# Will this change to a Trainium2 kernel pass its check?

The kernel runs 3 model parts in a row (swinl, vae, smol135) on the 8 cores of one Trainium2 chip. It is written with Tile and Bass and kept as a source tree under src/, which a build step joins into one file. The check builds it, runs it in the instruction-level simulator with the race detector on, and compares the outputs with a reference. The source before the change passes.

## The change

~~~diff
--- a/src/schedule.py
+++ b/src/schedule.py
@@ -93,22 +93,33 @@
 def finish(k):
     for _, rank in exchange.arms(k.pool):
         k.pool.wait_ge(k.sem("sent"), mixx.sent(rank) + 6 * 16 + 4 * 8)
-    out.arrived(k)
-    vout.arrived(k)
+def store(tc, *pairs):
+    tc.no_sync_barrier()
+    for arm in tc.SwitchCoreId([mybir.EngineType.SP], n=128):
+        if arm.logical % 8 == 0:
+            for out, src in pairs:
+                tc.nc.sync.dma_start(out, src)
+    tc.no_sync_barrier()
+FIRST_ONLY = {f"smol.{n}" for n in ("i2", "sign", "cosin")}
+FIRST_TOO = FIRST_ONLY | {
+    f"smol.{n}" for n in ("kc", "vc", "w_qk", "w_v", "w_o", "w_gu", "w_dn", "onesf", "maskL", "maskR", "diag", "sel", "rot", "xo", "q2")
+}
+SECOND_TOO = {"vae.y1", "vae.identf", "vae.junk", "ident", "vecs", "mhalf"}
 def run(tc, ins, outs):
     k = Ctx(tc, ins, outs)
-    nc = tc.nc
-    stage0 = nc.dram_tensor("y0_stage", [1280, 768], BF)
-    stage1 = nc.dram_tensor("y1_stage", [768, 512], BF)
-    with tc.tile_critical():
+    stage0 = tc.nc.dram_tensor("y0_stage", [1280, 768], BF)
+    stage1 = tc.nc.dram_tensor("y1_stage", [768, 512], BF)
+    first = [ap for name, ap in k.t.items() if not name.startswith("smol.") or name in FIRST_TOO] + k.bank
+    second = [ap for name, ap in k.t.items() if name.startswith("smol.") and name not in FIRST_ONLY or name in SECOND_TOO] + k.bank
+    with tc.tile_critical(done={(k.sem("vout.y1_act"), 1): first, (k.sem("vout.y1_dve"), 1): first}):
         load(k)
         swinl(k)
         vae(k, stage0, stage1)
+        out.arrived(k)
+    store(tc, (outs[0][:, :], stage0[:, :]))
+    with tc.tile_critical(done={(k.sem("y2.act"), 1): second, (k.sem("y2.dve"), 1): second}):
         smol135(k)
         finish(k)
-    for arm in tc.SwitchCoreId([mybir.EngineType.SP], n=128):
-        if arm.logical % 8 == 0:
-            nc.sync.dma_start(outs[2][:, :], k.t["smol.y2"][:16])
-            nc.sync.dma_start(outs[1][:, :], stage1[:, :])
-            nc.sync.dma_start(outs[0][:, :], stage0[:, :])
+        vout.arrived(k)
+    store(tc, (outs[1][:, :], stage1[:, :]), (outs[2][:, :], k.t["smol.y2"][:16]))
 
--- a/src/smol135/ffn.py
+++ b/src/smol135/ffn.py
@@ -91,7 +91,7 @@
         exchange.send_all(k, [exchange.transfer(arm, 0, engines, [(rows, part)], k.sem("y2.in"))], k.sem("sent"))
 def total(k):
     t = k.t
-    ident, x4T, y2 = t["vae.identf"], t["smol.x4T"], t["smol.y2"][: c.TOK]
+    ident, x4T, y2, part = t["vae.identf"], t["smol.x4T"], t["smol.y2"][: c.TOK], t["smol.part"][: c.TOK]
     for _, rank in exchange.arms(k.pe):
         if rank:
             continue
@@ -109,11 +109,11 @@
             cols = slice(c.HALF * half, c.HALF * (half + 1))
             k.pe.matmul(k.bank[c.B_OUT[half]][: c.TOK, : c.HALF], t["smol.sel"], t["smol.parts"][:, cols], start=False, stop=True, skip_group_check=True).then_inc(k.sem("y2.pe"), 1)
     for _, rank in exchange.arms(k.act):
-        if rank == 0:
-            k.act.wait_ge(k.sem("y2.pe"), 1)
-            k.act.copy(y2[:, : c.HALF], k.bank[c.B_OUT[0]][: c.TOK, : c.HALF])
+        k.act.wait_ge(k.sem("sffn.part" if rank else "y2.pe"), 1)
+        src = k.bank[c.B_OUT[0]][: c.TOK, : c.HALF] if rank == 0 else part[:, : c.HALF]
+        k.act.copy(y2[:, : c.HALF], src).then_inc(k.sem("y2.act"), 1)
     for _, rank in exchange.arms(k.dve):
-        if rank == 0:
-            k.dve.wait_ge(k.sem("y2.pe"), 2)
-            k.dve.tensor_copy(y2[:, c.HALF :], k.bank[c.B_OUT[1]][: c.TOK, : c.HALF])
+        k.dve.wait_ge(*((k.sem("sffn.part_dve"), 1) if rank else (k.sem("y2.pe"), 2)))
+        src = k.bank[c.B_OUT[1]][: c.TOK, : c.HALF] if rank == 0 else part[:, c.HALF :]
+        k.dve.tensor_copy(y2[:, c.HALF :], src).then_inc(k.sem("y2.dve"), 1)
 
--- a/src/smol135/mix.py
+++ b/src/smol135/mix.py
@@ -7,8 +7,6 @@
     p = t["smol.p"].rearrange("p (n r) -> p n r", r=c.ROWS)
     out = k.bank[c.B_MIX][: c.ROWS, : 6 * c.HD]
     k.pe.wait_ge(*landed(k, c.L_V))
-    k.pe.wait_ge(k.sem("vout.y1_act"), 1)
-    k.pe.wait_ge(k.sem("vout.y1_dve"), 1)
     for n in range(c.NT):
         k.pe.wait_ge(k.sem("scores.p"), 1 if n < 12 else 2)
         k.pe.matmul(out, p[:, n], t["smol.vc"][:, :, n], start=n == 0, stop=False)
--- a/src/smol135/plan.py
+++ b/src/smol135/plan.py
@@ -44,7 +44,6 @@
         ("smol.x4T", [5, 16], F32, "sgather", "end"),
         ("smol.xg4", [5, 16], BF, "sffn", "sffn"),
         ("smol.sq4", [5, 16], F32, "sffn", "sffn"),
-        ("smol.ss4", [16], F32, "sffn", "sffn"),
         ("smol.rs4", [16], F32, "sffn", "sffn"),
         ("smol.gate", [2, 16], F32, "sffn", "sffn"),
         ("smol.up", [2, 16], F32, "sffn", "sffn"),
--- a/src/smol135/qkv.py
+++ b/src/smol135/qkv.py
@@ -11,7 +11,6 @@
     bank = k.bank16[c.B_X][:, : 4 * c.TOK].rearrange("p (k n) -> p k n", k=4)
     k.pe.wait_ge(k.sem("vattn.out"), 1)
     for kt in range(4):
-        k.pe.wait_ge(k.sem("vout.y1_act" if kt < 2 else "vout.y1_dve"), 1)
         last = k.pe.transpose(bank[:, kt], t["vae.y1"][rows, 128 * kt : 128 * (kt + 1)], t["ident"][rows, rows])
     last.then_inc(k.sem("sqkv.x"), 1)
     k.dve.wait_ge(k.sem("sqkv.x"), 1)
~~~

## Review

Nothing has been printed yet beyond the change itself, which splits one critical section into two with done maps and drops waits in mix.py and qkv.py. This read asks what src/schedule.py holds before the change: how the stages are ordered and what load does.

~~~text
$ cat -n src/schedule.py | sed -n '1,80p'
1	from concourse import mybir
2	from src.common import consts, exchange, stream
3	from src.common.ctx import Ctx
4	from src.common.dt import ACT, BF
5	from src.smol135 import ffn, mix, prep, scores
6	from src.smol135 import loads as smol_loads
7	from src.smol135 import qkv as smol_qkv
8	from src.swinl import attn, down, ln1, ln2, mixx, out, qkv, up, wo
9	from src.swinl import loads as swinl_loads
10	from src.vae import attend, conv, hand, query, vout
11	from src.vae import loads as vae_loads
12	def load(k):
13	    stream.issue(k, [*consts.loads(k, 0), *swinl_loads.value_bias(k)], k.act)
14	    swinl_loads.inputs(k)
15	    stream.issue(k, swinl_loads.attention(k))
16	    swinl_loads.own_rows(k)
17	    consts.clear(k)
18	    small = [*consts.loads(k, 1), *swinl_loads.rows(k), *vae_loads.rows(k)]
19	    k.sp.wait_ge(k.sem("consts.clear"), 1)
20	    for i, one in enumerate(swinl_loads.mlp(k)):
21	        stream.issue(k, [one, *small[6 * i : 6 * i + 6]])
22	    stream.issue(k, vae_loads.all_of(k))
23	    stream.issue(k, smol_loads.cache(k, "k"))
24	    stream.issue(k, smol_loads.attention(k, (k.sem("gn2.in"), 16)))
25	    stream.issue(k, smol_loads.cache(k, "v", (k.sem("x2r.in"), 16)))
26	    stream.issue(k, smol_loads.mlp(k))
27	def swinl(k):
28	    consts.make(k)
29	    consts.turn(k, 0, 7)
30	    ln1.run(k)
31	    qkv.prepare(k)
32	    hand.prepare(k)
33	    prep.constants(k)
34	    consts.residual_tiles(k)
35	    qkv.first(k)
36	    attn.run(k)
37	    mixx.send(k, "attn.mixed")
38	    hand.pads(k)
39	    consts.turn(k, 1, 5)
40	    wo.run(k)
41	    ln2.statistics(k)
42	    query.turn_weights(k)
43	    ln2.turn(k)
44	    up.run(k)
45	    conv.preload(k, ACT.Silu)
46	    down.matmuls(k, 0, 0, 0, 24)
47	    down.evacuate(k, 0, 0)
48	def vae(k, stage0, stage1):
49	    down.matmuls(k, 0, 1, 0, 8)
50	    hand.transposes(k)
51	    hand.exchange_edges(k)
52	    down.matmuls(k, 0, 1, 8, 24)
53	    down.evacuate(k, 0, 1)
54	    hand.edges(k)
55	    out.send(k, stage0, 0)
56	    down.matmuls(k, 1, 0, 0, 12)
57	    conv.first_norm(k)
58	    down.matmuls(k, 1, 0, 12, 18)
59	    conv.first(k)
60	    conv.exchange_stats(k)
61	    down.matmuls(k, 1, 0, 18, 24)
62	    down.evacuate(k, 1, 0)
63	    down.matmuls(k, 1, 1, 0, 24)
64	    down.evacuate(k, 1, 1)
65	    conv.second_norm(k)
66	    out.send(k, stage0, 1)
67	    conv.second(k)
68	    conv.residual(k)
69	    prep.rotation(k)
70	    for chunk in range(9):
71	        prep.turn_keys(k, chunk, chunk % 2, (k.sem("x2.dve"), 3))
72	    query.rows_of_x2(k)
73	    query.norm(k)
74	    query.project(k)
75	    attend.run(k)
76	    vout.run(k)
77	    vout.send(k, stage1)
78	def smol135(k):
79	    smol_qkv.tokens(k)
80	    smol_qkv.norm(k)
~~~

Lines 1 to 80 gave the stage order, with the calls of load at lines 13 to 26, some of them given waits on gn2.in or x2r.in, and vout.run and vout.send last in vae. It did not show finish or the end of smol135. This read asks what lines 78 to 125 of src/schedule.py hold: the smol135 order and the old finish and store.

~~~text
$ cat -n src/schedule.py | sed -n '78,125p'
78	def smol135(k):
79	    smol_qkv.tokens(k)
80	    smol_qkv.norm(k)
81	    smol_qkv.project(k)
82	    smol_qkv.rotate(k)
83	    scores.matmuls(k)
84	    smol_qkv.values(k)
85	    scores.softmax(k)
86	    mix.matmuls(k)
87	    conv.preload(k, ACT.Silu)
88	    ffn.project(k)
89	    ffn.norm(k)
90	    ffn.hidden(k)
91	    ffn.down(k)
92	    ffn.total(k)
93	def finish(k):
94	    for _, rank in exchange.arms(k.pool):
95	        k.pool.wait_ge(k.sem("sent"), mixx.sent(rank) + 6 * 16 + 4 * 8)
96	    out.arrived(k)
97	    vout.arrived(k)
98	def run(tc, ins, outs):
99	    k = Ctx(tc, ins, outs)
100	    nc = tc.nc
101	    stage0 = nc.dram_tensor("y0_stage", [1280, 768], BF)
102	    stage1 = nc.dram_tensor("y1_stage", [768, 512], BF)
103	    with tc.tile_critical():
104	        load(k)
105	        swinl(k)
106	        vae(k, stage0, stage1)
107	        smol135(k)
108	        finish(k)
109	    for arm in tc.SwitchCoreId([mybir.EngineType.SP], n=128):
110	        if arm.logical % 8 == 0:
111	            nc.sync.dma_start(outs[2][:, :], k.t["smol.y2"][:16])
112	            nc.sync.dma_start(outs[1][:, :], stage1[:, :])
113	            nc.sync.dma_start(outs[0][:, :], stage0[:, :])
~~~

The stage order is known, and smol.ss4 leaves the plan. This search asks who uses ss4 anywhere in src, and who sets or waits on vout.y1, y2.act, y2.dve, sffn.part, sent and smol.part.

~~~text
$ grep -rnE 'ss4|y1_act|y1_dve|y2\.|sffn\.part|"sent"|smol\.part"|smol\.y2|sem\("vout' src
src/swinl/mixx.py:29:            exchange.send_all(k, moves, k.sem("sent"))
src/swinl/out.py:9:        exchange.send_all(k, [move], k.sem("sent"))
src/vae/vout.py:16:        k.pe.transpose(bank, mix[: c.Q, 128 * kt : 128 * (kt + 1)], k.t["ident"][: c.Q, : c.Q]).then_inc(k.sem("vout.turned"), 1)
src/vae/vout.py:20:            k.act.wait_ge(k.sem("vout.turned"), 4)
src/vae/vout.py:23:            k.dve.wait_ge(k.sem("vout.turned"), 2)
src/vae/vout.py:47:                last.then_inc(k.sem("vout.pe"), 1)
src/vae/vout.py:48:    k.act.wait_ge(k.sem("vout.pe"), 1)
src/vae/vout.py:49:    k.act.copy(y1[: c.Q, :256], k.bank[c.B_RES[0]][: c.Q, :256]).then_inc(k.sem("vout.y1_act"), 1)
src/vae/vout.py:50:    k.dve.wait_ge(k.sem("vout.pe"), 2)
src/vae/vout.py:51:    k.dve.tensor_copy(y1[: c.Q, 256:], k.bank[c.B_RES[1]][: c.Q, :256]).then_inc(k.sem("vout.y1_dve"), 1)
src/vae/vout.py:57:        k.pool.wait_ge(k.sem("vout.y1_act"), 1)
src/vae/vout.py:58:        k.pool.wait_ge(k.sem("vout.y1_dve"), 1)
src/vae/vout.py:59:        exchange.send_all(k, [move], k.sem("sent"))
src/vae/query.py:40:    exchange.gather(k, t["vae.x2rows"][: c.OWN], t["vae.x2r"][: c.OWN], k.sem("x2r.in"), k.sem("sent"))
src/vae/hand.py:40:    exchange.gather(k, t["vae.all1"], mine, k.sem("hand.in"), k.sem("sent"))
src/vae/conv.py:47:    exchange.gather(k, k.t["vae.all2"], k.t["vae.mine2"], k.sem("gn2.in"), k.sem("sent"))
src/vae/conv.py:79:    exchange.gather(k, t["vae.all3"], mine, k.sem("gn3.in"), k.sem("sent"))
src/vae/conv.py:80:    exchange.gather(k, t["vae.x2T"], t["vae.x2b"].rearrange("p k n -> p (k n)"), k.sem("x2T.in"), k.sem("sent"))
src/schedule.py:95:        k.pool.wait_ge(k.sem("sent"), mixx.sent(rank) + 6 * 16 + 4 * 8)
src/schedule.py:111:            nc.sync.dma_start(outs[2][:, :], k.t["smol.y2"][:16])
src/smol135/mix.py:10:    k.pe.wait_ge(k.sem("vout.y1_act"), 1)
src/smol135/mix.py:11:    k.pe.wait_ge(k.sem("vout.y1_dve"), 1)
src/smol135/mix.py:37:        t["smol.mixrows"][: c.TOK], t["smol.m18"][: c.ROWS], remote_sem=k.sem("smix.in"), local_sem=k.sem("sent"),
src/smol135/plan.py:47:        ("smol.ss4", [16], F32, "sffn", "sffn"),
src/smol135/plan.py:53:        ("smol.part", [576], F32, "sffn", "end"),
src/smol135/plan.py:54:        ("smol.y2", [576], BF, "sffn", "end"),
src/smol135/ffn.py:73:    part = t["smol.part"][: c.TOK]
src/smol135/ffn.py:83:    k.act.copy(part[:, : c.HALF], k.bank[c.B_DN[0]][: c.TOK, : c.HALF]).then_inc(k.sem("sffn.part"), 1)
src/smol135/ffn.py:85:    k.dve.tensor_copy(part[:, c.HALF :], k.bank[c.B_DN[1]][: c.TOK, : c.HALF]).then_inc(k.sem("sffn.part_dve"), 1)
src/smol135/ffn.py:89:        k.pool.wait_ge(k.sem("sffn.part"), 1)
src/smol135/ffn.py:90:        k.pool.wait_ge(k.sem("sffn.part_dve"), 1)
src/smol135/ffn.py:91:        exchange.send_all(k, [exchange.transfer(arm, 0, engines, [(rows, part)], k.sem("y2.in"))], k.sem("sent"))
src/smol135/ffn.py:94:    ident, x4T, y2 = t["vae.identf"], t["smol.x4T"], t["smol.y2"][: c.TOK]
src/smol135/ffn.py:107:        k.pe.wait_ge(k.sem("y2.in"), 8 * 8)
src/smol135/ffn.py:110:            k.pe.matmul(k.bank[c.B_OUT[half]][: c.TOK, : c.HALF], t["smol.sel"], t["smol.parts"][:, cols], start=False, stop=True, skip_group_check=True).then_inc(k.sem("y2.pe"), 1)
src/smol135/ffn.py:113:            k.act.wait_ge(k.sem("y2.pe"), 1)
src/smol135/ffn.py:117:            k.dve.wait_ge(k.sem("y2.pe"), 2)
src/smol135/qkv.py:14:        k.pe.wait_ge(k.sem("vout.y1_act" if kt < 2 else "vout.y1_dve"), 1)
~~~

The search printed the string ss4 at plan.py line 47 alone, so no other line holds that string; y2.act and y2.dve occur nowhere before the change. The critical sections now carry a done map. This search asks where docs explain the done map of tile_critical.

~~~text
$ grep -rnE 'tile_critical|done=|no_sync_barrier' docs
(library or docs, not printed)
~~~

The search pointed to docs/trainium-docs/programming-models/02-tile.md, where lines 118 to 180 treat critical sections and done. A left-out tensor is a separate case at line 160. This read asks the exact rules at entry and exit with done, and which duties fall to the kernel.

~~~text
$ cat -n docs/trainium-docs/programming-models/02-tile.md | sed -n '116,182p'
(library or docs, not printed)
~~~

The page says that done= takes away the entry wait and the drain, but that the drains stay, with a warning, where done= omits a tensor which the context writes or which alloc_sbuf_tensor_at placed, or where the body has a sem_clear or dma_reset. Listed semaphores are counted until the context closes, and the body has to wait for any DMA whose semaphore is unlisted. Hazards: PE reading vae.y1 or reusing banks without the removed waits; stage1 stored before arrival; a false done value. This read asks how src/vae/vout.py turns, copies, sends and awaits y1.

~~~text
$ cat -n src/vae/vout.py | sed -n '1,75p'
1	from src.common import exchange
2	from src.common.consts import vec
3	from src.common.dt import ACT, ALU
4	from src.common.stream import landed
5	from src.vae import config as c
6	from src.vae.query import by_input
7	def run(k):
8	    t = k.t
9	    a, d = t["vae.a"][:, 2], t["vae.d"][:, 2]
10	    mix, mixT, mv, y1 = (t[f"vae.{n}"] for n in ("mix", "mixT", "mvT", "y1"))
11	    for kt in (0, 2, 1, 3):
12	        if kt < 2:
13	            k.pe.wait_ge(k.sem("vattn.exp"), 2)
14	        k.pe.wait_ge(k.sem("vattn.out" if kt < 2 else "vattn.out_dve"), 1)
15	        bank = k.bank16[c.B_MT[kt % 2]][:, 128 * (kt // 2) : 128 * (kt // 2) + c.Q]
16	        k.pe.transpose(bank, mix[: c.Q, 128 * kt : 128 * (kt + 1)], k.t["ident"][: c.Q, : c.Q]).then_inc(k.sem("vout.turned"), 1)
17	    for kt in range(c.KT):
18	        src = k.bank16[c.B_MT[kt % 2]][:, 128 * (kt // 2) : 128 * (kt // 2) + c.Q]
19	        if kt % 2:
20	            k.act.wait_ge(k.sem("vout.turned"), 4)
21	            k.act.activation(mixT[:, kt], src, ACT.Identity, bias=d[:, kt : kt + 1], scale=a[:, kt : kt + 1]).then_inc(k.sem("tiles.act"), 1)
22	        else:
23	            k.dve.wait_ge(k.sem("vout.turned"), 2)
24	            k.dve.tensor_scalar(mixT[:, kt], src, a[:, kt : kt + 1], d[:, kt : kt + 1], ALU.mult, ALU.add).then_inc(k.sem("tiles.dve"), 1)
25	    k.pe.wait_ge(*landed(k, c.L_V))
26	    by_input(k, t["vae.w_v"], mixT, c.B_V, c.MIXT)
27	    for co in range(c.KT):
28	        src = k.bank[c.B_V[co]][:, : c.Q]
29	        if co % 2:
30	            k.act.wait_ge(k.sem("tiles.pe"), 8 + co + 1)
31	            k.act.activation(mv[:, co], src, ACT.Identity, bias=vec(k, "vae_b_v", co)).then_inc(k.sem("tiles.act"), 1)
32	        else:
33	            k.dve.wait_ge(k.sem("tiles.pe"), 8 + co + 1)
34	            k.dve.tensor_scalar(mv[:, co], src, vec(k, "vae_b_v", co), None, ALU.add).then_inc(k.sem("tiles.dve"), 1)
35	    k.pe.wait_ge(*landed(k, c.L_O))
36	    k.pe.wait_ge(k.sem("x2r.act"), 2)
37	    for half in (0, 1):
38	        cols = slice(256 * half, 256 * half + 256)
39	        k.pe.matmul(k.bank[c.B_RES[half]][: c.Q, :256], t["ones"][0:1, : c.Q], t["vae.row_o"][0:1, cols], start=False, stop=False, skip_group_check=True)
40	    for co in range(c.KT):
41	        k.pe.wait_ge(k.sem("tiles.act" if co % 2 else "tiles.dve"), c.MVT + co // 2 + 1)
42	        for half in (0, 1):
43	            cols = slice(256 * half, 256 * half + 256)
44	            out = k.bank[c.B_RES[half]][: c.Q, :256]
45	            last = k.pe.matmul(out, mv[:, co], t["vae.w_o"][:, co, cols], start=False, stop=co == c.KT - 1, skip_group_check=True)
46	            if co == c.KT - 1:
47	                last.then_inc(k.sem("vout.pe"), 1)
48	    k.act.wait_ge(k.sem("vout.pe"), 1)
49	    k.act.copy(y1[: c.Q, :256], k.bank[c.B_RES[0]][: c.Q, :256]).then_inc(k.sem("vout.y1_act"), 1)
50	    k.dve.wait_ge(k.sem("vout.pe"), 2)
51	    k.dve.tensor_copy(y1[: c.Q, 256:], k.bank[c.B_RES[1]][: c.Q, :256]).then_inc(k.sem("vout.y1_dve"), 1)
52	def send(k, stage):
53	    for arm, rank in exchange.arms(k.pool):
54	        engines = exchange.take(list(range(16)), rank, 0, 8)
55	        rows = stage[c.OWN * rank : c.OWN * (rank + 1), :]
56	        move = exchange.transfer(arm, 0, engines, [(rows, k.t["vae.y1"][: c.OWN])], k.sem("y1.in"))
57	        k.pool.wait_ge(k.sem("vout.y1_act"), 1)
58	        k.pool.wait_ge(k.sem("vout.y1_dve"), 1)
59	        exchange.send_all(k, [move], k.sem("sent"))
60	def arrived(k):
61	    for _, rank in exchange.arms(k.sp):
62	        if rank == 0:
63	            k.sp.wait_ge(k.sem("y1.in"), 8 * 8)
~~~

vout.arrived puts its y1.in wait on k.sp for rank 0, and vout.send reads vae.y1 on k.pool after both copies. This read asks how src/swinl/out.py sends and awaits the stage0 rows, and which engine holds that wait before the new first store.

~~~text
$ cat -n src/swinl/out.py | sed -n '1,30p'
1	from src.common import exchange
2	from src.swinl import config as c
3	def send(k, stage, part):
4	    for arm, rank in exchange.arms(k.pool):
5	        n, first = c.PART[part], 96 * rank if part == 0 else 768 + 64 * rank
6	        engines = exchange.take(list(range(16)), rank, 0, 8)
7	        move = exchange.transfer(arm, 0, engines, [(stage[first : first + n, :], k.t["swinl.y0"][:n, part])], k.sem("y0.in"))
8	        k.pool.wait_ge(k.sem("down.y0"), 2 * part + 2)
9	        exchange.send_all(k, [move], k.sem("sent"))
10	def arrived(k):
11	    for _, rank in exchange.arms(k.sp):
12	        if rank == 0:
13	            k.sp.wait_ge(k.sem("y0.in"), 8 * 2 * 8)
~~~

out.arrived also waits on k.sp, so the first store follows it on one engine. The change widens the copies in ffn.total to every rank. This read asks how lines 80 to 120 of src/smol135/ffn.py order smol.part, smol.y2 and the banks across the ranks.

~~~text
$ cat -n src/smol135/ffn.py | sed -n '80,125p'
80	            last = k.pe.matmul(k.bank[c.B_DN[half]][: c.TOK, : c.HALF], t["smol.hid"][: c.HID, m], t["smol.w_dn"][: c.HID, m, cols], start=m == 0, stop=m == 1)
81	        last.then_inc(k.sem("sffn.down"), 1)
82	    k.act.wait_ge(k.sem("sffn.down"), 1)
83	    k.act.copy(part[:, : c.HALF], k.bank[c.B_DN[0]][: c.TOK, : c.HALF]).then_inc(k.sem("sffn.part"), 1)
84	    k.dve.wait_ge(k.sem("sffn.down"), 2)
85	    k.dve.tensor_copy(part[:, c.HALF :], k.bank[c.B_DN[1]][: c.TOK, : c.HALF]).then_inc(k.sem("sffn.part_dve"), 1)
86	    for arm, rank in exchange.arms(k.pool):
87	        engines = exchange.take(list(range(16)), rank, 0, 8)
88	        rows = t["smol.parts"][c.TOK * rank : c.TOK * (rank + 1)]
89	        k.pool.wait_ge(k.sem("sffn.part"), 1)
90	        k.pool.wait_ge(k.sem("sffn.part_dve"), 1)
91	        exchange.send_all(k, [exchange.transfer(arm, 0, engines, [(rows, part)], k.sem("y2.in"))], k.sem("sent"))
92	def total(k):
93	    t = k.t
94	    ident, x4T, y2 = t["vae.identf"], t["smol.x4T"], t["smol.y2"][: c.TOK]
95	    for _, rank in exchange.arms(k.pe):
96	        if rank:
97	            continue
98	        k.pe.wait_ge(k.sem("smix.dve"), 5)
99	        for half in (0, 1):
100	            first = True
101	            for kt, n in enumerate(c.KT):
102	                lo, hi = max(128 * kt, c.HALF * half), min(128 * kt + n, c.HALF * (half + 1))
103	                if lo < hi:
104	                    out = k.bank[c.B_OUT[half]][: c.TOK, lo - c.HALF * half : hi - c.HALF * half]
105	                    k.pe.matmul(out, x4T[:n, kt], ident[:n, lo - 128 * kt : hi - 128 * kt], start=first, stop=False, skip_group_check=True)
106	                    first = False
107	        k.pe.wait_ge(k.sem("y2.in"), 8 * 8)
108	        for half in (0, 1):
109	            cols = slice(c.HALF * half, c.HALF * (half + 1))
110	            k.pe.matmul(k.bank[c.B_OUT[half]][: c.TOK, : c.HALF], t["smol.sel"], t["smol.parts"][:, cols], start=False, stop=True, skip_group_check=True).then_inc(k.sem("y2.pe"), 1)
111	    for _, rank in exchange.arms(k.act):
112	        if rank == 0:
113	            k.act.wait_ge(k.sem("y2.pe"), 1)
114	            k.act.copy(y2[:, : c.HALF], k.bank[c.B_OUT[0]][: c.TOK, : c.HALF])
115	    for _, rank in exchange.arms(k.dve):
116	        if rank == 0:
117	            k.dve.wait_ge(k.sem("y2.pe"), 2)
118	            k.dve.tensor_copy(y2[:, c.HALF :], k.bank[c.B_OUT[1]][: c.TOK, : c.HALF])
~~~

The vout and out waits sit on k.sp ahead of the stores. Open: the PE path of the second section into memory of the first. The PE waits on vout.y1_act and vout.y1_dve were removed from qkv.tokens. This read asks what src/smol135/qkv.py waits for on each engine, and which tiles and banks it uses.

~~~text
$ cat -n src/smol135/qkv.py | sed -n '1,80p'
1	from src.common import exchange
2	from src.common.consts import vec
3	from src.common.dt import ALU, AX
4	from src.common.stream import landed
5	from src.smol135 import config as c
6	from src.vae import config as v
7	def tokens(k):
8	    t, s = k.t, k.sem("sqkv.dve")
9	    x3T, xo = t["smol.x3T"], t["smol.xo"]
10	    rows = slice(96, 112)
11	    bank = k.bank16[c.B_X][:, : 4 * c.TOK].rearrange("p (k n) -> p k n", k=4)
12	    k.pe.wait_ge(k.sem("vattn.out"), 1)
13	    for kt in range(4):
14	        k.pe.wait_ge(k.sem("vout.y1_act" if kt < 2 else "vout.y1_dve"), 1)
15	        last = k.pe.transpose(bank[:, kt], t["vae.y1"][rows, 128 * kt : 128 * (kt + 1)], t["ident"][rows, rows])
16	    last.then_inc(k.sem("sqkv.x"), 1)
17	    k.dve.wait_ge(k.sem("sqkv.x"), 1)
18	    for _, rank in exchange.arms(k.dve):
19	        own = slice(c.OWN * rank, c.OWN * (rank + 1))
20	        k.dve.tensor_copy(xo[:, :4], bank[:, :, own]).then_inc(s, 1)
21	        k.dve.tensor_copy(xo[:64, 4], bank[:64, 0, own]).then_inc(s, 1)
22	    k.dve.tensor_copy(x3T[:, :4], bank).then_inc(s, 1)
23	    k.dve.tensor_copy(x3T[:64, 4], bank[:64, 0]).then_inc(s, 1)
24	def norm(k):
25	    t, s = k.t, k.sem("sqkv.dve")
26	    xo = t["smol.xo"]
27	    k.dve.wait_ge(s, 2)
28	    gain = vec(k, "smol135_g_a", 0, 5).unsqueeze(2).to_broadcast([128, 5, c.OWN])
29	    k.dve.tensor_tensor(t["smol.xg"], xo, gain, ALU.mult).then_inc(s, 1)
30	    k.dve.tensor_tensor(t["smol.sq"], xo, xo, ALU.mult).then_inc(s, 1)
31	    k.dve.wait_ge(s, 6)
32	    k.dve.tensor_reduce(t["smol.ss"], t["smol.sq"].rearrange("p k n -> p n k"), AX.X, ALU.add).then_inc(s, 1)
33	    k.pe.wait_ge(s, 7)
34	    k.pe.wait_ge(k.sem("smol.consts"), 7)
35	    k.pe.matmul(k.bank[c.B_MS][:, : c.OWN], t["smol.onesf"], t["smol.ss"], start=True, stop=True).then_inc(k.sem("sqkv.ms"), 1)
36	    rsqrt(k, t["smol.rs"], k.bank[c.B_MS][:, : c.OWN], "sqkv.ms", "sqkv.mean", "sqkv.rs")
37	def rsqrt(k, out, sums, ready, mean, done):
38	    k.dve.wait_ge(k.sem(ready), 1)
39	    k.dve.tensor_scalar(out, sums, 1.0 / c.DIM, c.EPS, ALU.mult, ALU.add).then_inc(k.sem(mean), 1)
40	    k.pool.wait_ge(k.sem(mean), 1)
41	    n = out.shape[1]
42	    half = k.t["mhalf"][:, 0:1].to_broadcast([128, n])
43	    k.pool.tensor_tensor(out, out, half, ALU.pow).then_inc(k.sem(done), 1)
44	def project(k):
45	    t, s = k.t, k.sem("sqkv.dve")
46	    w, xg, xn = t["smol.w_qk"], t["smol.xg"], t["smol.xn"]
47	    bank = k.bank[c.B_QK][:, : 6 * c.OWN].rearrange("p (m n) -> p m n", n=c.OWN)
48	    k.pe.wait_ge(*landed(k, c.L_QK))
49	    k.pe.wait_ge(s, 5)
50	    k.pe.wait_ge(k.sem("tiles.dve"), v.MIXT + 2)
51	    for m in range(6):
52	        for kt, n in enumerate(c.KT):
53	            last = k.pe.matmul(bank[:, m], w[:n, kt, 128 * m : 128 * (m + 1)], xg[:n, kt], start=m == kt == 0, stop=kt == 4, skip_group_check=True)
54	    last.then_inc(k.sem("sqkv.qk"), 1)
55	    rs = t["smol.rs"].unsqueeze(1)
56	    k.dve.wait_ge(k.sem("sqkv.rs"), 1)
57	    k.dve.tensor_tensor(xn, xg, rs.to_broadcast([128, 5, c.OWN]), ALU.mult).then_inc(s, 1)
58	    k.dve.wait_ge(k.sem("sqkv.qk"), 1)
59	    k.dve.tensor_tensor(t["smol.qkT"], bank, rs.to_broadcast([128, 6, c.OWN]), ALU.mult).then_inc(s, 1)
60	def rotate(k):
61	    t = k.t
62	    k.pe.wait_ge(k.sem("sqkv.dve"), 9)
63	    k.pe.wait_ge(k.sem("smol.rot"), 6)
64	    k.pe.wait_ge(k.sem("tiles.act"), v.MVT + 2)
65	    k.pe.wait_ge(k.sem("tiles.dve"), v.MVT + 2)
66	    for odd in (0, 1):
67	        rows = slice(64 * odd, 64 * odd + 64)
68	        heads = t["smol.qkT"][rows].rearrange("p m b -> p (m b)")
69	        for half in (0, 1):
70	            last = k.pe.matmul(k.bank[c.B_ROT[odd]][64 * half : 64 * half + 64, :12], t["smol.rot"][rows], heads, start=True, stop=True)
71	        last.then_inc(k.sem("sqkv.turned"), 1)
72	    for half in (0, 1):
73	        rows = slice(64 * half, 64 * half + 64)
74	        heads = t["smol.q2"][rows, half].rearrange("p b (m two) -> p m b two", two=2)
75	        src = [k.bank[c.B_ROT[odd]][rows, :12].rearrange("p (m b) -> p m b", b=c.OWN) for odd in (0, 1)]
76	        k.dve.wait_ge(k.sem("sqkv.turned"), 1)
77	        k.dve.tensor_copy(heads[:, :, :, 0], src[0]).then_inc(k.sem("sqkv.q2"), 1)
78	        k.act.wait_ge(k.sem("sqkv.turned"), 2)
79	        k.act.copy(heads[:, :, :, 1], src[1]).then_inc(k.sem("sqkv.q2_act"), 1)
80	def values(k):
~~~

qkv.tokens transposes rows 96 to 111 of vae.y1 into bank16[B_X]. The PE waits removed from mix.matmuls stood ahead of its first matmul into bank B_MIX. This read asks what src/smol135/mix.py does around that bank, and what waits remain ahead of each engine.

~~~text
$ cat -n src/smol135/mix.py | sed -n '1,50p'
1	from src.common import exchange
2	from src.common.dt import ALU, AX
3	from src.common.stream import landed
4	from src.smol135 import config as c
5	def matmuls(k):
6	    t = k.t
7	    p = t["smol.p"].rearrange("p (n r) -> p n r", r=c.ROWS)
8	    out = k.bank[c.B_MIX][: c.ROWS, : 6 * c.HD]
9	    k.pe.wait_ge(*landed(k, c.L_V))
10	    k.pe.wait_ge(k.sem("vout.y1_act"), 1)
11	    k.pe.wait_ge(k.sem("vout.y1_dve"), 1)
12	    for n in range(c.NT):
13	        k.pe.wait_ge(k.sem("scores.p"), 1 if n < 12 else 2)
14	        k.pe.matmul(out, p[:, n], t["smol.vc"][:, :, n], start=n == 0, stop=False)
15	    k.pe.wait_ge(k.sem("sqkv.vnew"), 1)
16	    vnew = t["smol.vnew"][: c.OWN].unsqueeze(1).to_broadcast([c.OWN, 2, c.KV * c.HD])
17	    k.pe.matmul(out, p[: c.OWN, c.NT], vnew, start=False, stop=True).then_inc(k.sem("smix.pe"), 1)
18	    s = k.sem("smix.dve")
19	    k.dve.wait_ge(k.sem("scores.p"), 2)
20	    k.dve.tensor_reduce(t["smol.psum"], t["smol.p"].rearrange("p (n r) -> p r n", r=c.ROWS), AX.X, ALU.add).then_inc(s, 1)
21	    k.pe.wait_ge(s, 1)
22	    k.pe.matmul(k.bank[c.B_SUM][: c.ROWS, 0:1], t["smol.psum"], t["smol.onesf"][:, 0:1], start=True, stop=True).then_inc(k.sem("smix.sum"), 1)
23	    k.dve.wait_ge(k.sem("smix.sum"), 1)
24	    k.dve.reciprocal(t["smol.rinv"][: c.ROWS], k.bank[c.B_SUM][: c.ROWS, 0:1]).then_inc(s, 1)
25	    k.dve.wait_ge(s, 2)
26	    k.dve.tensor_scalar(t["smol.pick"][: c.ROWS], t["smol.diag"][: c.ROWS], t["smol.rinv"][: c.ROWS, 0:1], None, ALU.mult).then_inc(s, 1)
27	    k.dve.wait_ge(s, 3)
28	    blocks = t["smol.blocks"][: c.ROWS]
29	    pick = t["smol.pick"][: c.ROWS].unsqueeze(2).to_broadcast([c.ROWS, 6, c.HD])
30	    k.dve.wait_ge(k.sem("smix.pe"), 1)
31	    k.dve.tensor_tensor(blocks, out.rearrange("p (q e) -> p q e", q=6), pick, ALU.mult).then_inc(s, 1)
32	    k.dve.wait_ge(s, 4)
33	    with k.nc.allow_low_precision("each sum has one term that is not zero"):
34	        k.dve.tensor_reduce(t["smol.m18"][: c.ROWS], blocks.rearrange("p q e -> p e q"), AX.X, ALU.add).then_inc(s, 1)
35	    k.pool.wait_ge(s, 5)
36	    k.pool.remote_dma_broadcast_einops(
37	        t["smol.mixrows"][: c.TOK], t["smol.m18"][: c.ROWS], remote_sem=k.sem("smix.in"), local_sem=k.sem("sent"),
38	        repeat="R (b h) e -> S (R b) (h e)", sizes={"b": c.OWN},
39	    )
~~~

With lines 10 and 11 gone, mix.py names no y1 semaphore ahead of its matmuls into B_MIX. The change adds the module-level names store, FIRST_ONLY, FIRST_TOO and SECOND_TOO. This search asks where those names occur in src, and which banks stand behind B_RES, B_X, B_MIX and B_SUM.

~~~text
$ grep -rnE 'def store|FIRST_|SECOND_|sem_clear|dma_reset|all_engine_barrier|def (main|join|build|inline)|handshake|\bB_[A-Z0-9]+(, B_[A-Z0-9]+)* =' src
src/swinl/config.py:16:B_Q, B_K, B_V = 6, 7, (0, 1, 2)
src/swinl/config.py:17:B_S, B_PT, B_MIX = (0, 1, 2), (3, 4, 5), (6, 7)
src/swinl/config.py:18:B_WO = ((0, 1), (2, 3))
src/swinl/config.py:19:B_LN2 = ((4, 5), (6, 7))
src/swinl/config.py:20:B_UP = (0, 1, 2, 3)
src/swinl/config.py:21:B_DOWN = ((4, 5), (6, 7))
src/vae/config.py:11:B_HAND, B_GROUP = 0, 1
src/vae/config.py:12:B_C1, B_C2 = (2, 3, 4, 5), (0, 1, 6, 7)
src/vae/config.py:13:B_KT = (4, 5)
src/vae/config.py:14:B_RES = (2, 3)
src/vae/config.py:15:B_GROUP3 = 4
src/vae/config.py:16:B_Q, B_QK = (0, 1, 6, 7), (4, 5, 0, 1)
src/vae/config.py:17:B_S, B_PT, B_MIX, B_MT, B_V = (6, 7), (0, 1), (4, 5), (6, 7), (0, 1, 4, 5)
src/smol135/config.py:12:B_X, B_MS, B_QK, B_ROT, B_S = 4, 5, 6, (0, 1), 7
src/smol135/config.py:13:B_MX, B_MB, B_MIX, B_SUM, B_NEW = 4, 5, 2, 3, 6
src/smol135/config.py:14:B_MT, B_O, B_MS2, B_GU, B_DN, B_OUT = 0, 1, 4, 5, (6, 7), (2, 3)
src/build.py:145:    def joined(self):
src/build.py:168:def main():
~~~

B_MIX is bank 2 and B_SUM bank 3, the B_RES pair that the y1 copies read; B_X is bank 4. The name search showed no def store and no FIRST_ or SECOND_ name. The Rust side of done was not read. The question is whether the changed kernel passes.

## Verdict

1. The change splits the section, stores y0 between the halves, drops PE waits on vout.y1_act and vout.y1_dve, and adds done maps.
2. Before, qkv.py 14 and mix.py 10-11 guarded PE's read of vae.y1 and banks 2 and 3 (B_RES; smol B_MIX, B_SUM). Now vae.y1 and k.bank stand under both keys, vout.y1_act raised at vout.py 49 and vout.y1_dve at 51. The Tile page lets code behind a section wait for a listed tile's values where it depends on what the body did with that tile, and has each engine of a done= section wait, on entry, for a draining section before it. PE runs tokens ahead of mix. This risk weighs most; one of the two likely closes it.
3. Counts: the other y1 waits, vout.py 57-58, lie in the first section, so no entry count is added to them. y2.act and y2.dve rise once in each rank's arm.
4. Stores: out.arrived and vout.arrived wait on k.sp, the storing engine, with a no_sync_barrier before each store. y2 is listed under both y2 keys.
5. Other ranks copy smol.part behind sffn.part or sffn.part_dve; Pool's send also only reads it.
6. ss4 is named only in the plan.
7. stage0 and stage1 are unlisted, so drains likely stay.
8. Open, weighed as small: refusal of the lists, as the page stops the compile where listed memory other than a tile overlaps a pool or a tensor outside its aliases.

Forecast: passes.

## The check

~~~text
tile_stack_swinl_vae_smol135.py: 42 modules, 1872 lines
Relative error of output 0 in the simulator: 4.070e-03
Relative error of output 1 in the simulator: 4.721e-03
Relative error of output 2 in the simulator: 5.783e-03
1 passed
~~~

## What the pass rests on

The kernel passed, with relative errors of 4.070e-03, 4.721e-03 and 5.783e-03. Whether the sections keep drains, which would order the halves without the done values, stayed open. This search asks whether check.log holds a warning on drains, done or left-out tensors.

~~~text
$ grep -rnE 'drain|done|left|warn|WARN' check.log
1:WARNING: tile_critical section (traced at src/schedule.py:114) still waits and drains, because done= leaves out y0_stage, y1_stage
~~~

check.log line 1 warns that the section traced at src/schedule.py line 114, by the diff the first, keeps its drains because y0_stage and y1_stage are left out; no such line was printed for the second. The question is whether the y2.dve key alone keeps the last store behind the DVE copy of smol.y2.

The second section seems to have no drain, so its done map orders the SP store of smol.y2 behind the copies in ffn.total. The y2.act value covers the first half, copied by ACT; y2.dve covers the second half, copied by DVE, on rank 0 behind y2.pe 2. This patch takes away the y2.dve key and keeps every instruction and increment. On rank 0, SP should then start the DMA of smol.y2 once ACT is done, with nothing ordering it behind the DVE write, which the race detector should report as a data race.

~~~diff
--- a/src/schedule.py
+++ b/src/schedule.py
@@ -117,7 +117,7 @@
         vae(k, stage0, stage1)
         out.arrived(k)
     store(tc, (outs[0][:, :], stage0[:, :]))
-    with tc.tile_critical(done={(k.sem("y2.act"), 1): second, (k.sem("y2.dve"), 1): second}):
+    with tc.tile_critical(done={(k.sem("y2.act"), 1): second}):
         smol135(k)
         finish(k)
         vout.arrived(k)
~~~

The kernel should build, then likely fail on worker 1 with a RaceCondition between the DVE write of the second half of smol.y2 and the SP DMA that reads it; less likely an uninitialized read of smol.y2.

~~~text
tile_stack_swinl_vae_smol135.py: 42 modules, 1872 lines
E   concourse.bass_interp.WorkerFailure: Worker process crashed during simulation: 1 (exit code 1)
E   Worker 1 raised RuntimeError: Attempt to read data for sbuf tensor timed_kernel/smol_y2_222 (id: 135) accessed memory that's potentially conflicting with
E     - timed_kernel/swinl_h2T_111 (debug: Some(OpDebugInfo(OpDebugInfoData { op_name: None, tensorizer_id: None, filename: Some("tile_stack_swinl_vae_smol135.py"), lineno: Some(249), bass_funcname: Some("common_arena__place"), kernel_name: Some("test_tile_stack_swinl_vae_smol135:timed_kernel"), 
E    [len(self.mem_ids) = 146]
E   caused by RuntimeError: in instruction I-31598: OpDebugInfo(OpDebugInfoData { op_name: None, tensorizer_id: None, filename: Some("tile_stack_swinl_vae_smol135.py"), lineno: Some(1832), bass_funcname: Some("schedule__store"), kernel_name: Some("test_tile_stack_swinl_vae_smol135:timed_kernel"), 
1 failed
~~~

## Why

In src/smol135/ffn.py, total has ACT copy one half of smol.y2 and raise y2.act, and DVE copy the other and raise y2.dve. The second section's done= lists the tile under both keys; the last store, on SP, reads it. The changed kernel passed; with only the y2.dve key removed, worker 1 failed in schedule__store on a read of smol.y2 potentially conflicting with swinl_h2T, which bears out that this key held the store behind the DVE copy. What now orders PE behind the y1 copies is not isolated: the first section still waits and drains. The try's forecast slipped in naming a RaceCondition first; the failure was that read. In these runs the store of smol.y2 held behind a section without done= and behind one with both writers' keys, and failed once the DVE key was gone.

Read before the verdict: src/schedule.py:1-80, src/schedule.py:78-125, docs/trainium-docs/programming-models/02-tile.md:116-182, src/vae/vout.py:1-75, src/swinl/out.py:1-30, src/smol135/ffn.py:80-125, src/smol135/qkv.py:1-80, src/smol135/mix.py:1-50.
